# Will this change to a Trainium2 kernel pass its check?

The kernel runs 3 model parts in a row (unet, mamba780, pythia1b) on the 8 cores of one Trainium2 chip. It is written with Tile and Bass and kept as a source tree under src/, which a build step joins into one file. The check builds it, runs it in the instruction-level simulator with the race detector on, and compares the outputs with a reference. The source before the change passes.

## The change

~~~diff
--- a/src/unet/attend.py
+++ b/src/unet/attend.py
@@ -1,32 +1,35 @@
 from concourse import mybir
 from src.common import pe, softmax
 from src.common.tables import EXP, preload
-from src.unet import qkv
+from src.unet.qkv import Heads
 ALU = mybir.AluOpType
 UNITS = ((0, 0), (1, 0), (0, 1), (1, 1), (0, 2), (1, 2), (2, 0), (2, 1), (0, 3), (1, 3))
 SCORE, TURN, OUT, MIX = (0, 1, 2), (3, 4), (5, 6), 7
 N = len(UNITS)
+ON_DVE = (3, 5, 7, 9)
+ORDER = "V0 s0 s1 e0 s2 V1 e1 t0 V2 s3 e2 t1 V3 w0 Q e3 t2 s4 w1 A e4 t3 s5 w2 B e5 t4 w3 C s6 e6 t5 w4 s7 e7 t6 w5 s8 e8 t7 w6 s9 e9 t8 w7 t9 w8 w9"
 def run(k, n):
     nc, a = k.nc, k.arena
     T, A, V, bank, ident = nc.tensor, nc.scalar, nc.vector, a.bank, a["ident"]
-    kT, qT, kq3, q3, v = (a["un." + n] for n in ("kT", "qT", "kq3", "q3", "v"))
     p, pT, mix, total, nmax = (a["un." + n] for n in ("p", "pT", "mix", "sum", "nmax"))
     with k.sections.open("un.attend") as s:
         preload(k, EXP)
-        ready, rest = qkv.run(k, s, n)
-        s.act.hold(T, ready["qT"])
-        s.dve.hold(T, ready["kT"])
+        heads = Heads(k, s, n)
+        kT, qT, kq3, q3, v = heads.kT, heads.qT, heads.kq3, heads.q3, heads.v
         scored, highest, raised, turned, copied, mixed, scaled = ([0] * N for _ in range(7))
         def score(u):
             h, i = UNITS[u]
             if u >= 3:
                 s.act.hold(T, raised[u - 3])
             if h == 2:
-                s.aux.hold(T)
-                s.act.hold(T, ready["third"])
+                s.dve.hold(T, heads.shifted)
+            elif i < 2:
+                s.act.hold(T, heads.asked)
+                s.dve.hold(T, heads.keyed)
+            else:
+                s.dve.hold(T, heads.asked_rest)
             q, key = (q3[:, 128 * i : 128 * i + 128], kq3[0:64, :]) if h == 2 else (qT[64 * h : 64 * h + 64, 128 * i : 128 * i + 128], kT[64 * h : 64 * h + 64, :])
             scored[u] = s.pe.up(T.matmul(bank[SCORE[u % 3]][:, :], lhsT=q, rhs=key, start=True, stop=True))
-        def peak(u):
             s.pe.hold(V, scored[u])
             highest[u] = softmax.peak(nc, s, nmax[:, u : u + 1], bank[SCORE[u % 3]][:, :])
         def soften(u):
@@ -36,28 +39,29 @@
             raised[u] = softmax.power(nc, s, p[:, u % 3, :], bank[SCORE[u % 3]][:, :], nmax[:, u : u + 1], total[:, u : u + 1])
         def turn(u):
             s.act.hold(T, raised[u])
-            if u == 0:
-                s.dve.hold(T, ready["v"])
-                s.act.hold(T, ready["third"])
             if u >= 2:
-                s.act.hold(T, copied[u - 2])
+                line, count = copied[u - 2]
+                line.hold(T, count)
             half = a.half(TURN[u % 2])
             turned[u] = s.pe.up(pe.turn(T, half, (p[:, u % 3, 128 * r : 128 * r + 128] for r in range(4)), ident[:, :]))
-            s.pe.hold(A, turned[u])
+            line, e, copy = (s.dve, V, V.tensor_copy) if u in ON_DVE else (s.act, A, A.copy)
+            s.pe.hold(e, turned[u])
             if u >= 3:
-                s.pe.hold(A, mixed[u - 3])
-            copied[u] = s.act.up(A.copy(out=pT[:, u % 3, :], in_=half[:, 0:512]))
+                s.pe.hold(e, mixed[u - 3])
+            copied[u] = line, line.up(copy(out=pT[:, u % 3, :], in_=half[:, 0:512]))
         def weigh(u):
             h, i = UNITS[u]
-            s.act.hold(T, copied[u])
-            if u >= 2:
-                s.dve.hold(T, scaled[u - 2])
+            line, count = copied[u]
+            line.hold(T, count)
+            s.dve.hold(T, scaled[u - 2] if u >= 2 else heads.valued[3])
             out = bank[OUT[u % 2]][:, 0:64]
             mixed[u] = s.pe.up(pe.group(T, out, ((pT[:, u % 3, 128 * r : 128 * r + 128], v[:, r, 64 * h : 64 * h + 64]) for r in range(4))))
             s.act.hold(V, raised[u])
             softmax.inverse(nc, s, total[:, u : u + 1])
             s.pe.hold(V, mixed[u])
             scaled[u] = s.dve.up(V.tensor_scalar(out=mix[:, i, 64 * h : 64 * h + 64], in0=out, scalar1=total[:, u : u + 1], scalar2=None, op0=ALU.mult))
+            if u in after:
+                send(*after[u])
         def send(out, cols, tiles):
             s.dve.hold(T)
             half, n = a.half(MIX), out.shape[0]
@@ -66,28 +70,15 @@
             s.dve.done(out)
         pair, third = slice(0, 128), slice(128, 192)
         after = {3: (a["un.mixsa"], pair, (0, 1)), 5: (a["un.mixsb"], pair, (2,)), 7: (a["un.mixs3"], third, (0, 1)), 9: (a["un.mixsc"], pair, (3,))}
-        for u in (0, 1):
-            score(u)
-            peak(u)
-        soften(0)
-        ready["v"], ready["third"] = rest()
-        score(2)
-        peak(2)
-        for u in range(N + 1):
-            if u + 3 < N:
-                score(u + 3)
-                peak(u + 3)
-            if u + 1 < N:
-                soften(u + 1)
-            if u < N:
-                turn(u)
-            if u:
-                weigh(u - 1)
-                if u - 1 in after:
-                    send(*after[u - 1])
+        steps = {"s": score, "e": soften, "t": turn, "w": weigh, "V": heads.value}
+        pieces = {"Q": heads.rest, "A": lambda: heads.third(0), "B": lambda: heads.third(1), "C": heads.shift}
+        heads.first()
+        for step in ORDER.split():
+            pieces[step]() if step in pieces else steps[step[0]](int(step[1:]))
+        heads.owned()
         s.pe.owns(kT, qT, kq3, q3, v, ident)
-        s.act.owns(qT, kq3)
-        s.dve.owns(kT, v)
+        s.act.owns(qT)
+        s.dve.owns(kT, qT, kq3, q3, v)
         for c in (s.pe, s.act, s.dve):
             c.owns(p, pT, mix, total, nmax, *bank)
 
--- a/src/unet/norm.py
+++ b/src/unet/norm.py
@@ -81,18 +81,22 @@
         if on_act:
             return s.act, s.act.up(A.activation(out=out, in_=src, func=ACT.Silu if silu else ACT.Identity, bias=bias, scale=scale))
         return s.dve, s.dve.up(V.tensor_scalar(out=out, in0=src, scalar1=scale, scalar2=bias, op0=ALU.mult, op1=ALU.add))
-    for half, whole, parts in ((0, 3, ((3, 6), (6, 10))), (1, 0, ((0, 5), (5, 10)))):
-        for t in range(whole if silu else ROW):
-            done = affine(half, t, silu)
-            ready[half].append((s.act, edge()) if silu and t == 0 else done)
-        for lo, hi in parts if silu else ():
+    for t in range(0 if silu else ROW):
+        for half in (0, 1):
+            ready[half].append(affine(half, t, half and t % 3))
+    for half, whole, parts in ((0, 3, ((3, 6), (6, 10))), (1, 0, ((0, 5), (5, 10)))) if silu else ():
+        for t in range(whole):
+            done = affine(half, t, True)
+            ready[half].append(done if t else (s.act, edge()))
+        for lo, hi in parts:
             s.dve.hold(A, [affine(half, t, False)[1] for t in range(lo, hi)][-1])
             cols = H[:, lo:hi, PAD + 256 * half + half : PAD + 256 * half + 256]
             ready[half].extend([(s.act, s.act.up(A.activation(out=cols, in_=cols, func=ACT.Silu)))] * (hi - lo))
     every = [AB, H, *R[0], *R[1]]
     s.dve.owns(*every)
+    s.act.owns(AB, H, *R[not silu])
     if silu:
-        s.act.owns(AB, H, *R[0], mid)
+        s.act.owns(mid)
         s.dve.owns(mid)
     s.pe.owns(H)
     return ready
--- a/src/unet/plan.py
+++ b/src/unet/plan.py
@@ -5,7 +5,7 @@
         "vec", 0,
         ("un.g1", [80, 2], BF16), ("un.b1", [80, 2], BF16), ("un.g2", [80, 2], BF16), ("un.b2", [80, 2], BF16),
         ("un.g3", [80, 2], BF16), ("un.b3", [80, 2], BF16),
-        ("un.bq", [128, 1], BF16), ("un.bk", [128, 1], BF16), ("un.b3kq", [128, 1], BF16), ("un.colf", [128, 3], F32),
+        ("un.bq", [128, 1], BF16), ("un.bk", [128, 1], BF16), ("un.b3kq", [128, 1], BF16), ("un.colf", [128, 4], F32),
         ("un.cb1", [2, 160], BF16), ("un.cb2", [1, 160], BF16), ("un.bo", [1, 160], BF16), ("un.bv", [1, 192], BF16),
         ("un.st", [80, 4, 6], F32), ("un.mv", [80, 2], F32), ("un.gm", [80, 2], F32), ("un.ga", [80, 2], F32), ("un.var", [80, 1], F32), ("un.mid", [128, 5, 2], F32),
         *((f"un.ab{n}", [80, 4], F32) for n in "01"), *((f"un.AB{n}", [128, 5, 4], F32) for n in "01"),
--- a/src/unet/qkv.py
+++ b/src/unet/qkv.py
@@ -5,46 +5,56 @@
 from src.unet.config import EOF_SCALE, PAD, ROW
 ALU = mybir.AluOpType
 ACT = mybir.ActivationFunctionType
-def run(k, s, n):
-    nc, a = k.nc, k.arena
-    T, bank, A, V = nc.tensor, a.bank, nc.scalar, nc.vector
-    kT, qT, kq3, q3, v, col = a["un.kT"], a["un.qT"], a["un.kq3"], a["un.q3"], a["un.v"], a["un.colf"]
-    KQ3, KT, QT, VAL = bank[7], bank[0], bank[1], bank[2:6]
-    three, H, normed = ((KQ3, a["un.w3"]), (KT, a["un.wk2"]), (QT, a["un.wq2"])), a["un.H"], norm.apply(k, s, n, False)
-    def project(side, at_once):
-        made, order = [], [(n, t) for t in range(ROW) for n in range(3)]
-        for n, t in order if at_once else sorted(order):
-            acc, w = three[n]
-            line, count = normed[side][t]
-            if n == 0:
-                line.hold(T, count)
-            ins = T.matmul(acc[:, 256 * side : 256 * side + 256], lhsT=w[:, t, :], rhs=H[:, t, PAD + 256 * side : PAD + 256 * side + 256], start=t == 0, stop=t == ROW - 1)
-            if t == ROW - 1:
-                made.append(s.pe.up(ins))
-        return made
-    def value(i):
-        at = PAD + 128 * i
-        terms = [(a["ones"][0:1, 0:128], a["un.bv"][:, :])] + [(H[:, t, at : at + 128], a["un.wv2"][:, t, :]) for t in range(ROW)]
-        s.pe.hold(V, s.pe.up(group(T, VAL[i][:, 0:192], terms)))
-        return s.dve.up(V.tensor_copy(out=v[:, i, :], in_=VAL[i][:, 0:192]))
-    project(0, True)
-    value(0)
-    value(1)
-    made = project(1, False)
-    s.pe.hold(A, made[0])
-    s.act.up(A.activation(out=kq3[64:128, :], in_=KQ3[64:128, :], func=ACT.Identity, bias=col[64:128, 2:3], scale=EOF_SCALE))
-    s.pe.hold(V, made[1])
-    keyed = s.dve.up(V.tensor_scalar(out=kT[:, :], in0=KT[:, :], scalar1=col[:, 0:1], scalar2=None, op0=ALU.add))
-    s.pe.hold(A, made[2])
-    asked = s.act.up(A.activation(out=qT[:, :], in_=QT[:, :], func=ACT.Identity, bias=col[:, 1:2], scale=EOF_SCALE))
-    s.act.chain(A)
-    s.aux.up(A.dma_start(out=q3[:, :], in_=kq3[64:128, bass.ds(k.apid % 2 * 256, 256)]), 16)
-    s.pe.owns(a["un.wv2"], a["un.bv"], a["ones"], *(w for _, w in three))
-    s.act.owns(col)
-    s.aux.owns(kq3, q3)
-    s.dve.owns(col)
-    def rest():
-        last = [value(i) for i in (2, 3)][-1]
-        return last, s.act.up(A.activation(out=kq3[0:64, :], in_=KQ3[0:64, :], func=ACT.Identity, bias=col[0:64, 2:3], scale=1.0))
-    return {"qT": asked, "kT": keyed}, rest
+KEYS, FIRST, VALUE, REST = 3, 4, (5, 6), 7
+class Heads:
+    def __init__(self, k, s, n):
+        self.k, self.s, self.T, self.V, self.valued = k, s, k.nc.tensor, k.nc.vector, []
+        self.normed = norm.apply(k, s, n, False)
+        for name in ("kT", "qT", "kq3", "q3", "v", "H", "wk2", "wq2", "wv2", "w3", "colf"):
+            setattr(self, name, k.arena["un." + name])
+    def _times(self, out, w, first, last, tiles=range(ROW)):
+        for t in tiles:
+            ins = self.T.matmul(out, lhsT=w[:, t, :], rhs=self.H[:, t, PAD + first : PAD + last], start=t == 0, stop=t == ROW - 1)
+        return ins
+    def first(self):
+        k, s, A, col, bank = self.k, self.s, self.k.nc.scalar, self.colf, self.k.arena.bank
+        for t in range(ROW):
+            for half in (0, 1):
+                line, count = self.normed[half][t]
+                line.hold(self.T, count)
+            self._times(bank[KEYS][:, :], self.wk2, 0, 512, (t,))
+            ins = self._times(bank[FIRST][:, 0:256], self.wq2, 0, 256, (t,))
+        made = s.pe.up(ins)
+        s.pe.hold(A, made)
+        self.asked = s.act.up(A.activation(out=self.qT[:, 0:256], in_=bank[FIRST][:, 0:256], func=ACT.Identity, bias=col[:, 1:2], scale=EOF_SCALE))
+        s.pe.hold(self.V, made)
+        self.keyed = s.dve.up(self.V.tensor_scalar(out=self.kT[:, :], in0=bank[KEYS][:, :], scalar1=col[:, 0:1], scalar2=None, op0=ALU.add))
+    def value(self, i):
+        s, a, at, out = self.s, self.k.arena, PAD + 128 * i, self.k.arena.bank[VALUE[i % 2]][:, 0:192]
+        if i >= 2:
+            s.dve.hold(self.T, self.valued[i - 2])
+        terms = [(a["ones"][0:1, 0:128], a["un.bv"][:, :])] + [(self.H[:, t, at : at + 128], self.wv2[:, t, :]) for t in range(ROW)]
+        s.pe.hold(self.V, s.pe.up(group(self.T, out, terms)))
+        self.valued.append(s.dve.up(self.V.tensor_copy(out=self.v[:, i, :], in_=out)))
+    def rest(self):
+        s, acc = self.s, self.k.arena.bank[REST][:, 0:256]
+        s.pe.hold(self.V, s.pe.up(self._times(acc, self.wq2, 256, 512)))
+        self.asked_rest = s.dve.up(self.V.tensor_scalar(out=self.qT[:, 256:512], in0=acc, scalar1=EOF_SCALE, scalar2=self.colf[:, 1:2], op0=ALU.mult, op1=ALU.add))
+    def third(self, part):
+        s, acc, col = self.s, self.k.arena.bank[REST][:, :], self.colf
+        s.dve.hold(self.T, self.asked_rest)
+        ins = self._times(acc, self.w3, 0, 512, range(5 * part, 5 * part + 5))
+        if part:
+            s.pe.hold(self.V, s.pe.up(ins))
+            self.thirds = s.dve.up(self.V.tensor_scalar(out=self.kq3[:, :], in0=acc, scalar1=col[:, 3:4], scalar2=col[:, 2:3], op0=ALU.mult, op1=ALU.add))
+    def shift(self):
+        s, acc = self.s, self.k.arena.bank[REST]
+        s.dve.hold(self.T, self.thirds)
+        s.pe.hold(self.V, s.pe.up(self.T.matmul(acc[0:64, :], lhsT=self.k.arena["ident"][:, 64:128], rhs=self.kq3[:, :], start=True, stop=True)))
+        self.shifted = s.dve.up(self.V.tensor_copy(out=self.q3[:, :], in_=acc[0:64, bass.ds(self.k.vpid % 2 * 256, 256)]))
+    def owned(self):
+        s, a = self.s, self.k.arena
+        s.pe.owns(self.wv2, self.w3, self.wk2, self.wq2, a["un.bv"], a["ones"])
+        s.act.owns(self.colf)
+        s.dve.owns(self.colf)
 
--- a/src/unet/setup.py
+++ b/src/unet/setup.py
@@ -15,6 +15,8 @@
         s.dve.up(V.tensor_scalar_mul(col[:, 1:2], a["un.bq"][:, :], EOF_SCALE))
         s.dve.up(V.tensor_copy(out=col[0:64, 2:3], in_=kq[0:64, :]))
         s.dve.up(V.tensor_scalar_mul(col[64:128, 2:3], kq[64:128, :], EOF_SCALE))
+        s.dve.up(V.memset(col[0:64, 3:4], 1.0))
+        s.dve.up(V.memset(col[64:128, 3:4], EOF_SCALE))
         s.dve.owns(col, kq, a["un.bk"], a["un.bq"])
 def cut(k):
     nc, a = k.nc, k.arena
~~~

## Review

Nothing has been read yet. The change rewrites the head projections, the attention order and the vector constants. Which files does the source tree hold, so that sections, arena, norm and attend can be followed?

~~~text
$ wc -l src/*
    1 src/NAME
  206 src/build.py
   43 src/common/arena.py
    9 src/common/columns.py
   64 src/common/consts.py
   34 src/common/exchange.py
   14 src/common/kit.py
   18 src/common/norm.py
   50 src/common/order.py
    9 src/common/pe.py
   10 src/common/softmax.py
   28 src/common/stream.py
    4 src/common/tables.py
    9 src/common/warm.py
   16 src/main.py
   12 src/mamba/config.py
   77 src/mamba/decay.py
   36 src/mamba/layer.py
   29 src/mamba/load.py
   45 src/mamba/mix.py
   29 src/mamba/plan.py
   83 src/mamba/prep.py
  128 src/mamba/project.py
   43 src/mamba/rows.py
   37 src/mamba/setup.py
   54 src/mamba/tail.py
   62 src/pythia/attend.py
    8 src/pythia/config.py
   29 src/pythia/finish.py
   17 src/pythia/layer.py
   27 src/pythia/load.py
   46 src/pythia/mlp.py
   53 src/pythia/norm.py
   32 src/pythia/plan.py
   40 src/pythia/qkv.py
   49 src/pythia/setup.py
   85 src/schedule.py
   92 src/unet/attend.py
   11 src/unet/config.py
   51 src/unet/conv.py
   35 src/unet/layer.py
   45 src/unet/load.py
  139 src/unet/norm.py
   22 src/unet/out.py
   42 src/unet/plan.py
   49 src/unet/qkv.py
   30 src/unet/setup.py
 2052 total
~~~

The listing gave 47 files, with src/unet/attend.py at 92 lines and src/common/order.py at 50. What do the counters of src/common/order.py do for up, hold, chain, owns, done and aux?

~~~text
$ cat -n src/common/order.py | sed -n '1,50p'
1	from contextlib import contextmanager
2	SETS = 6
3	LINES = ("pe", "act", "dve", "pool", "aux")
4	def views(tensors):
5	    return [t[:] for t in {t.name: t for t in tensors}.values()]
6	class Count:
7	    def __init__(self, tc, name):
8	        self.sem, self.n, self.tensors, self.early = tc.alloc_semaphore(name), 0, [], {}
9	    def up(self, ins, by=1):
10	        ins.then_inc(self.sem, by)
11	        self.n += by
12	        return self.n
13	    def hold(self, engine, n=None):
14	        n = self.n if n is None else n
15	        if n > 0:
16	            engine.wait_ge(self.sem, n)
17	    def owns(self, *tensors):
18	        self.tensors += tensors
19	    def done(self, *tensors):
20	        self.early.setdefault(self.n, []).extend(tensors)
21	    def chain(self, engine):
22	        self.hold(engine)
23	class Section:
24	    def __init__(self, counts):
25	        for c in counts:
26	            c.n, c.tensors, c.early = 0, [], {}
27	        self.pe, self.act, self.dve, self.pool, self.aux = counts
28	        self.rows, self.values, self.sums = [], [], []
29	    def all_own(self, *tensors):
30	        for c in (self.pe, self.act, self.dve, self.pool, self.aux):
31	            if c.n:
32	                c.owns(*tensors)
33	class Sections:
34	    def __init__(self, tc):
35	        self.tc, self.turn = tc, 0
36	        self.sets = [[Count(tc, f"{line}{i}") for line in LINES] for i in range(SETS)]
37	    @contextmanager
38	    def open(self, name):
39	        counts = self.sets[self.turn % SETS]
40	        self.turn += 1
41	        done, s, nc = {}, Section(counts), self.tc.nc
42	        with self.tc.tile_critical(name=name, done=done):
43	            yield s
44	            for c, engine in zip(counts, (nc.tensor, nc.scalar, nc.vector, nc.gpsimd)):
45	                if c.n in c.early and c.tensors:
46	                    c.hold(engine)
47	                    c.up(engine.nop())
48	            for c in counts:
49	                for n, tensors in sorted({**c.early, **({c.n: c.early.get(c.n, []) + c.tensors} if c.n else {})}.items()):
50	                    done[(c.sem, n)] = views(tensors)
~~~

The listing gave src/unet/attend.py at 92 lines. What are the waits, banks and owns calls of the attention before the change, and which lines remain around the changed ones?

~~~text
$ cat -n src/unet/attend.py | sed -n '1,80p'
1	from concourse import mybir
2	from src.common import pe, softmax
3	from src.common.tables import EXP, preload
4	from src.unet import qkv
5	ALU = mybir.AluOpType
6	UNITS = ((0, 0), (1, 0), (0, 1), (1, 1), (0, 2), (1, 2), (2, 0), (2, 1), (0, 3), (1, 3))
7	SCORE, TURN, OUT, MIX = (0, 1, 2), (3, 4), (5, 6), 7
8	N = len(UNITS)
9	def run(k, n):
10	    nc, a = k.nc, k.arena
11	    T, A, V, bank, ident = nc.tensor, nc.scalar, nc.vector, a.bank, a["ident"]
12	    kT, qT, kq3, q3, v = (a["un." + n] for n in ("kT", "qT", "kq3", "q3", "v"))
13	    p, pT, mix, total, nmax = (a["un." + n] for n in ("p", "pT", "mix", "sum", "nmax"))
14	    with k.sections.open("un.attend") as s:
15	        preload(k, EXP)
16	        ready, rest = qkv.run(k, s, n)
17	        s.act.hold(T, ready["qT"])
18	        s.dve.hold(T, ready["kT"])
19	        scored, highest, raised, turned, copied, mixed, scaled = ([0] * N for _ in range(7))
20	        def score(u):
21	            h, i = UNITS[u]
22	            if u >= 3:
23	                s.act.hold(T, raised[u - 3])
24	            if h == 2:
25	                s.aux.hold(T)
26	                s.act.hold(T, ready["third"])
27	            q, key = (q3[:, 128 * i : 128 * i + 128], kq3[0:64, :]) if h == 2 else (qT[64 * h : 64 * h + 64, 128 * i : 128 * i + 128], kT[64 * h : 64 * h + 64, :])
28	            scored[u] = s.pe.up(T.matmul(bank[SCORE[u % 3]][:, :], lhsT=q, rhs=key, start=True, stop=True))
29	        def peak(u):
30	            s.pe.hold(V, scored[u])
31	            highest[u] = softmax.peak(nc, s, nmax[:, u : u + 1], bank[SCORE[u % 3]][:, :])
32	        def soften(u):
33	            s.dve.hold(A, highest[u])
34	            if u >= 3:
35	                s.pe.hold(A, turned[u - 3])
36	            raised[u] = softmax.power(nc, s, p[:, u % 3, :], bank[SCORE[u % 3]][:, :], nmax[:, u : u + 1], total[:, u : u + 1])
37	        def turn(u):
38	            s.act.hold(T, raised[u])
39	            if u == 0:
40	                s.dve.hold(T, ready["v"])
41	                s.act.hold(T, ready["third"])
42	            if u >= 2:
43	                s.act.hold(T, copied[u - 2])
44	            half = a.half(TURN[u % 2])
45	            turned[u] = s.pe.up(pe.turn(T, half, (p[:, u % 3, 128 * r : 128 * r + 128] for r in range(4)), ident[:, :]))
46	            s.pe.hold(A, turned[u])
47	            if u >= 3:
48	                s.pe.hold(A, mixed[u - 3])
49	            copied[u] = s.act.up(A.copy(out=pT[:, u % 3, :], in_=half[:, 0:512]))
50	        def weigh(u):
51	            h, i = UNITS[u]
52	            s.act.hold(T, copied[u])
53	            if u >= 2:
54	                s.dve.hold(T, scaled[u - 2])
55	            out = bank[OUT[u % 2]][:, 0:64]
56	            mixed[u] = s.pe.up(pe.group(T, out, ((pT[:, u % 3, 128 * r : 128 * r + 128], v[:, r, 64 * h : 64 * h + 64]) for r in range(4))))
57	            s.act.hold(V, raised[u])
58	            softmax.inverse(nc, s, total[:, u : u + 1])
59	            s.pe.hold(V, mixed[u])
60	            scaled[u] = s.dve.up(V.tensor_scalar(out=mix[:, i, 64 * h : 64 * h + 64], in0=out, scalar1=total[:, u : u + 1], scalar2=None, op0=ALU.mult))
61	        def send(out, cols, tiles):
62	            s.dve.hold(T)
63	            half, n = a.half(MIX), out.shape[0]
64	            s.pe.hold(V, s.pe.up(pe.turn(T, half, (mix[:, i, cols] for i in tiles), ident[:, :])))
65	            s.dve.up(V.tensor_copy(out=out[:, :], in_=half[0:n, 0 : 128 * len(tiles)]))
66	            s.dve.done(out)
67	        pair, third = slice(0, 128), slice(128, 192)
68	        after = {3: (a["un.mixsa"], pair, (0, 1)), 5: (a["un.mixsb"], pair, (2,)), 7: (a["un.mixs3"], third, (0, 1)), 9: (a["un.mixsc"], pair, (3,))}
69	        for u in (0, 1):
70	            score(u)
71	            peak(u)
72	        soften(0)
73	        ready["v"], ready["third"] = rest()
74	        score(2)
75	        peak(2)
76	        for u in range(N + 1):
77	            if u + 3 < N:
78	                score(u + 3)
79	                peak(u + 3)
80	            if u + 1 < N:
~~~

The listing gave src/unet/norm.py at 139 lines. In which order does the part for the attention emit its work, and on which counters does it record it?

~~~text
$ cat -n src/unet/norm.py | sed -n '1,80p'
1	from concourse import mybir
2	from src.common import pe
3	from src.common.tables import LOGS, preload
4	from src.common.warm import busy
5	from src.unet.config import EPS, HALF, PAD, ROW, TILES
6	ALU = mybir.AluOpType
7	ACT = mybir.ActivationFunctionType
8	TURN, MIX = (4, 5), 6
9	class Rows:
10	    def __init__(self, k, s, src, n):
11	        self.k, self.s, self.src, self.n, self.read = k, s, src, n, []
12	    def turn(self, i):
13	        k, s, nc, a = self.k, self.s, self.k.nc, self.k.arena
14	        half, at = a.half(TURN[i % 2]), 256 * (i // 2)
15	        if i >= 2:
16	            line, n = self.read[i - 2]
17	            line.hold(nc.tensor, n)
18	        for j in (0, 1):
19	            ins = pe.turn(nc.tensor, half, [self.src[:, i, j::2]], a["ident"][:, :], at=at + 128 * j)
20	        s.pe.hold(nc.vector, s.pe.up(ins))
21	        self.tile = half[0:HALF, at : at + 256]
22	        self.read.append((s.dve, s.dve.up(nc.vector.bn_stats(out=a["un.st"][:, i, :], in_=self.tile))))
23	    def send(self, i, on_act):
24	        self.turn(i)
25	        s, nc, hs = self.s, self.k.nc, self.k.arena[f"un.hs{self.n}{i}"]
26	        if on_act:
27	            s.dve.hold(nc.scalar)
28	        line, copy = (s.act, nc.scalar.copy) if on_act else (s.dve, nc.vector.tensor_copy)
29	        self.read[i] = line, line.up(copy(out=hs[:, :], in_=self.tile))
30	        line.done(hs)
31	    def affine(self, which):
32	        k, s, nc, a = self.k, self.s, self.k.nc, self.k.arena
33	        st, mv, ga, var = (a["un." + n] for n in ("st", "mv", "ga", "var"))
34	        gain, bias, ab, mix = a[f"un.g{which}"], a[f"un.b{which}"], a[f"un.ab{self.n}"], a.bank[MIX]
35	        dve, V, A = s.dve, nc.vector, nc.scalar
36	        dve.chain(V)
37	        dve.up(V.bn_aggr(out=mv[:, :], in_=st[:, :, :].rearrange("p a b -> p (a b)")))
38	        dve.chain(V)
39	        dve.up(V.scalar_tensor_tensor(out=mv[:, 1:2], in0=mv[:, 0:1], scalar=mv[:, 0:1], in1=mv[:, 1:2], op0=ALU.mult, op1=ALU.add))
40	        dve.hold(nc.tensor)
41	        s.pe.up(nc.tensor.matmul(mix[0:HALF, 0:2], lhsT=a["gmix"][:, :], rhs=mv[:, :], start=True, stop=True))
42	        s.pe.hold(V)
43	        gm = a["un.gm"]
44	        dve.up(V.tensor_copy(out=gm[:, :], in_=mix[0:HALF, 0:2]))
45	        dve.chain(V)
46	        mean = gm[:, 0:1]
47	        dve.up(V.scalar_tensor_tensor(out=var[:, :], in0=mean, scalar=mean, in1=gm[:, 1:2], op0=ALU.mult, op1=ALU.subtract, reverse1=True))
48	        dve.chain(V)
49	        dve.up(V.tensor_scalar(out=var[:, :], in0=var[:, :], scalar1=0.0, scalar2=EPS, op0=ALU.max, op1=ALU.add))
50	        dve.hold(A)
51	        s.act.up(A.activation(out=var[:, :], in_=var[:, :], func=ACT.Ln))
52	        s.act.chain(A)
53	        s.act.up(A.activation(out=var[:, :], in_=var[:, :], func=ACT.Exp, scale=-0.5))
54	        dve.up(V.tensor_scalar(out=ga[:, :], in0=gain[:, :], scalar1=mean, scalar2=None, op0=ALU.mult))
55	        dve.chain(V)
56	        s.act.hold(V)
57	        dve.up(V.tensor_scalar(out=ab[:, 0:2], in0=gain[:, :], scalar1=var[:, 0:1], scalar2=None, op0=ALU.mult))
58	        dve.up(V.scalar_tensor_tensor(out=ab[:, 2:4], in0=ga[:, :], scalar=var[:, 0:1], in1=bias[:, :], op0=ALU.mult, op1=ALU.subtract, reverse1=True))
59	        dve.done(ab)
60	        turned = [a.bank[b] for b in TURN]
61	        s.pe.owns(self.src, a["gmix"], a["ident"], mv, mix, *turned)
62	        s.act.owns(var)
63	        dve.owns(st, mv, gm, ga, var, gain, bias, mix, *turned)
64	def apply(k, s, n, silu):
65	    nc, a = k.nc, k.arena
66	    A, V, H, AB, mid = nc.scalar, nc.vector, a["un.H"], a[f"un.AB{n}"], a["un.mid"]
67	    R = [[a[f"un.R{n}{half}{j}"] for j in (0, 1)] for half in (0, 1)]
68	    ready = ([], [])
69	    def edge():
70	        for j in (0, 1):
71	            s.dve.up(V.tensor_tensor(out=mid[:, :, j : j + 1], in0=R[1][j][:, :, 0:1], in1=AB[:, :, j : j + 1], op=ALU.mult))
72	        s.dve.chain(V)
73	        s.dve.up(V.tensor_tensor(out=mid[:, :, :], in0=mid[:, :, :], in1=AB[:, :, 2:4], op=ALU.add))
74	        s.dve.hold(A)
75	        return s.act.up(A.activation(out=H[:, :, PAD + 256 : PAD + 257], in_=mid[:, :, :].rearrange("p g j -> p (g j)").unsqueeze(2), func=ACT.Silu))
76	    def affine(half, t, on_act):
77	        g, j = divmod(t, 2)
78	        first = half if silu else 0
79	        out, src = H[:, t, PAD + 256 * half + first : PAD + 256 * half + 256], R[half][j][:, g, first:256]
80	        scale, bias = AB[:, g, j : j + 1], AB[:, g, 2 + j : 3 + j]
~~~

The listing gave src/unet/norm.py at 139 lines. Which lines past 80 stand around the changed loops, and which owns calls close them?

~~~text
$ cat -n src/unet/norm.py | sed -n '80,139p'
80	        scale, bias = AB[:, g, j : j + 1], AB[:, g, 2 + j : 3 + j]
81	        if on_act:
82	            return s.act, s.act.up(A.activation(out=out, in_=src, func=ACT.Silu if silu else ACT.Identity, bias=bias, scale=scale))
83	        return s.dve, s.dve.up(V.tensor_scalar(out=out, in0=src, scalar1=scale, scalar2=bias, op0=ALU.mult, op1=ALU.add))
84	    for half, whole, parts in ((0, 3, ((3, 6), (6, 10))), (1, 0, ((0, 5), (5, 10)))):
85	        for t in range(whole if silu else ROW):
86	            done = affine(half, t, silu)
87	            ready[half].append((s.act, edge()) if silu and t == 0 else done)
88	        for lo, hi in parts if silu else ():
89	            s.dve.hold(A, [affine(half, t, False)[1] for t in range(lo, hi)][-1])
90	            cols = H[:, lo:hi, PAD + 256 * half + half : PAD + 256 * half + 256]
91	            ready[half].extend([(s.act, s.act.up(A.activation(out=cols, in_=cols, func=ACT.Silu)))] * (hi - lo))
92	    every = [AB, H, *R[0], *R[1]]
93	    s.dve.owns(*every)
94	    if silu:
95	        s.act.owns(AB, H, *R[0], mid)
96	        s.dve.owns(mid)
97	    s.pe.owns(H)
98	    return ready
99	def first(k, n):
100	    nc, a = k.nc, k.arena
101	    T, A, V, ident = nc.tensor, nc.scalar, nc.vector, a["ident"]
102	    with k.sections.open("un.norm1") as s:
103	        preload(k, LOGS)
104	        rows, made, freed = Rows(k, s, a["un.x"], n), {}, {}
105	        def turn(i, j):
106	            every, half = a[f"un.rows{i}"], a.half((2 * i + j) % 4)
107	            if i >= 2:
108	                line, count = freed[i - 2, j]
109	                line.hold(T, count)
110	            made[i, j] = s.pe.up(pe.turn(T, half, (every[:, 2 * g + j :: ROW] for g in range(ROW // 2)), ident[:, :]))
111	            s.pe.owns(every)
112	        def keep(i, j, on_act=False):
113	            R, src = a[f"un.R{n}{i // 2}{j}"], a.half((2 * i + j) % 4)[:, 0:640].rearrange("p (g c) -> p g c", g=ROW // 2)
114	            line, e, copy = (s.act, A, A.copy) if on_act else (s.dve, V, V.tensor_copy)
115	            s.pe.hold(e, made[i, j])
116	            freed[i, j] = line, line.up(copy(out=R[:, :, 128 * (i % 2) : 128 * (i % 2) + 128], in_=src))
117	            line.done(R)
118	        for i in range(TILES):
119	            rows.turn(i)
120	        turn(0, 0)
121	        keep(0, 0, True)
122	        turn(0, 1)
123	        rows.affine(1)
124	        turn(1, 0)
125	        keep(1, 0, True)
126	        turn(1, 1)
127	        busy(k, s, 4)
128	        keep(0, 1)
129	        turn(2, 0)
130	        keep(2, 0, True)
131	        keep(1, 1)
132	        turn(2, 1)
133	        keep(2, 1)
134	        busy(k, s, 4)
135	        for j in (0, 1):
136	            turn(3, j)
137	            keep(3, j)
138	        for line in (s.pe, s.act, s.dve):
139	            line.owns(*a.bank[0:4])
~~~

The listing gave src/unet/qkv.py at 49 lines. How does the version before the change order its writes to kT, qT, kq3, q3 and v?

~~~text
$ cat -n src/unet/qkv.py | sed -n '1,49p'
1	import concourse.bass as bass
2	from concourse import mybir
3	from src.common.pe import group
4	from src.unet import norm
5	from src.unet.config import EOF_SCALE, PAD, ROW
6	ALU = mybir.AluOpType
7	ACT = mybir.ActivationFunctionType
8	def run(k, s, n):
9	    nc, a = k.nc, k.arena
10	    T, bank, A, V = nc.tensor, a.bank, nc.scalar, nc.vector
11	    kT, qT, kq3, q3, v, col = a["un.kT"], a["un.qT"], a["un.kq3"], a["un.q3"], a["un.v"], a["un.colf"]
12	    KQ3, KT, QT, VAL = bank[7], bank[0], bank[1], bank[2:6]
13	    three, H, normed = ((KQ3, a["un.w3"]), (KT, a["un.wk2"]), (QT, a["un.wq2"])), a["un.H"], norm.apply(k, s, n, False)
14	    def project(side, at_once):
15	        made, order = [], [(n, t) for t in range(ROW) for n in range(3)]
16	        for n, t in order if at_once else sorted(order):
17	            acc, w = three[n]
18	            line, count = normed[side][t]
19	            if n == 0:
20	                line.hold(T, count)
21	            ins = T.matmul(acc[:, 256 * side : 256 * side + 256], lhsT=w[:, t, :], rhs=H[:, t, PAD + 256 * side : PAD + 256 * side + 256], start=t == 0, stop=t == ROW - 1)
22	            if t == ROW - 1:
23	                made.append(s.pe.up(ins))
24	        return made
25	    def value(i):
26	        at = PAD + 128 * i
27	        terms = [(a["ones"][0:1, 0:128], a["un.bv"][:, :])] + [(H[:, t, at : at + 128], a["un.wv2"][:, t, :]) for t in range(ROW)]
28	        s.pe.hold(V, s.pe.up(group(T, VAL[i][:, 0:192], terms)))
29	        return s.dve.up(V.tensor_copy(out=v[:, i, :], in_=VAL[i][:, 0:192]))
30	    project(0, True)
31	    value(0)
32	    value(1)
33	    made = project(1, False)
34	    s.pe.hold(A, made[0])
35	    s.act.up(A.activation(out=kq3[64:128, :], in_=KQ3[64:128, :], func=ACT.Identity, bias=col[64:128, 2:3], scale=EOF_SCALE))
36	    s.pe.hold(V, made[1])
37	    keyed = s.dve.up(V.tensor_scalar(out=kT[:, :], in0=KT[:, :], scalar1=col[:, 0:1], scalar2=None, op0=ALU.add))
38	    s.pe.hold(A, made[2])
39	    asked = s.act.up(A.activation(out=qT[:, :], in_=QT[:, :], func=ACT.Identity, bias=col[:, 1:2], scale=EOF_SCALE))
40	    s.act.chain(A)
41	    s.aux.up(A.dma_start(out=q3[:, :], in_=kq3[64:128, bass.ds(k.apid % 2 * 256, 256)]), 16)
42	    s.pe.owns(a["un.wv2"], a["un.bv"], a["ones"], *(w for _, w in three))
43	    s.act.owns(col)
44	    s.aux.owns(kq3, q3)
45	    s.dve.owns(col)
46	    def rest():
47	        last = [value(i) for i in (2, 3)][-1]
48	        return last, s.act.up(A.activation(out=kq3[0:64, :], in_=KQ3[0:64, :], func=ACT.Identity, bias=col[0:64, 2:3], scale=1.0))
49	    return {"qT": asked, "kT": keyed}, rest
~~~

Hazards: (1) bank 7 shared by send, rest, third and shift; at w3 send reads bank 7, then shift waits for thirds alone; (2) banks 3 to 6 reused; (3) owns and entry waits of ACT; (4) kq3 and q3 waits; (5) wait cycles in ORDER. Where does the library detect races, and for PSUM too?

~~~text
$ grep -rnE '[Rr]ace.?(detect|condition|check)|detect_race' lib/concourse
(library or docs, not printed)
~~~

The source shows that sections are opened through tile_critical (src/common/order.py line 42). The chip pages may state how a race is judged. What do the docs say about races, PSUM and critical sections?

~~~text
$ grep -rnE 'race|critical' docs
(library or docs, not printed)
~~~

The old send keeps bank 7 for itself after line 73 and each send waits for the full vector count (line 62). The library grep pointed to lib/concourse/race_detector.pyi but not to its rules. Which memories and engines does that detector cover?

~~~text
$ grep -rnE 'PSUM|psum|same engine|class |def |order' lib/concourse/race_detector.pyi
(library or docs, not printed)
~~~

docs/SKILL.md pointed to a section of a Tile page. What does that page say on entry waits, engines and the done list?

~~~text
$ grep -rnE 'tile_critical|done=' docs/trainium-docs/programming-models/02-tile.md
(library or docs, not printed)
~~~

The detector class at lib/concourse/race_detector.pyi lines 44 to 48 covers two engines on one PSUM bank quadrant, and the page grep pointed to docs/trainium-docs/programming-models/02-tile.md line 118 for section entry. What does an engine wait for on entry with done, and what happens for tiles left out?

~~~text
$ cat -n docs/trainium-docs/programming-models/02-tile.md | sed -n '116,165p'
(library or docs, not printed)
~~~

The Tile page showed that ordering one instruction of a section body after another is left to the kernel, and the detector stub has a class for unordered use of one bank quadrant by two engines. Bank 7 stays unordered between the send of unit 3 and shift. Does the run confirm it?

## Verdict

1. The change moves the third-head projection into ORDER, on REST = bank 7, which is also MIX, the bank of send. Before, bank 7 was read out by rest() ahead of the first send, and each send waits for the full vector count (src/unet/attend.py line 62).
2. ORDER runs B, e5, t4, w3, C. B records thirds. w3 calls send for unit 3: the tensor engine transposes into bank 7 and the vector engine copies half[0:128, 0:256] to un.mixsa.
3. C (shift) makes the tensor engine wait only for thirds, a count send's own wait already covered. Nothing waits for the copy; the matmul writes acc[0:64, :], in the same bank and overlapping the partitions and bytes that the copy reads. Tile does not order one instruction of the body after another. This fires.
4. Banks 3 and 4: score 0 waits for keyed and asked before turns 0 and 1. Banks 5 and 6: weigh waits for valued[3] or scaled[u-2]. Closed.
5. q3, kq3 and late qT: score waits for shifted or asked_rest. p and pT: waits on turned[u-3] and mixed[u-3] remain. Closed.
6. Owners: norm gives AB, H and R1 to ACT; attend gives DVE kT, qT, kq3, q3, v. Closed.
7. Each wait names a count emitted before it, so no cycle appears inside the section. Offsets by vpid in PSUM were not checked for refusal.

Forecast: data race.

## The check

~~~text
tile_stack_unet_mamba780_pythia1b.py: 45 modules, 1899 lines
E   concourse.bass_interp.WorkerRaceCondition: Worker process crashed during simulation: 1 (exit code 1), 2 (exit code 1), 3 (exit code 1), 4 (exit code 1), 5 (exit code 1), 6 (exit code 1), 7 (exit code 1), 8 (exit code 1)
E   Worker 1 raised bass_rust.PsumBankConflict: PSUM bank conflict (core 0): DVE READ(bank7) and the earlier PE WRITE(bank7) both use PSUM bank 7, partitions 0-31, and nothing orders them: the earlier instruction is PE instruction #526 and engine DVE is only synchronized with PE instructions through #525. Two engines may not access one 2048-byte PSUM bank within the same 32-partition quadrant at the same time, reads included and whether or not their bytes overlap (here partitions 0-63 on PE and 0-127 on DVE): the bank is one single-ported RAM per partition and the hardware does not arbitrate. On trn2 the NEFF runs to completion and NRT reports TRAINIUM_NC_ERROR_TYPE_PSUM_COLLISION (NRT_EXEC_COMPLETED_WITH_ERR, code 1004), a colliding read can return corrupted data and a colliding Activation or DVE write is mostly dropped; measured for every pairing of a PE write, an Activation read or write and a DVE read or write in one block, clean across quadrants and across banks. Order the two with a semaphore wait, or put them on different banks. (neuron-cc's scheduler fences such pairs, in a p
E   Prior Instruction I-1528 :  PE Matmult wait:S[dve2]>=35 out=[dt.float32@bank7_set:[[512, 64], [1, 512]]] in=[dt.bfloat16@timed_kernel/un_kq3_189_set:[[512, 128], [1, 512]], dt.bfloat16@timed_kernel/ident_102_set+64:[[128, 128], [1, 64]]] start_tensor_calc=True stop_tensor_calc=True tile_size=(128, 64) tile_position=(0, 0)  update:S[pe2]++1 layer=timed_kernel
E   Current Instruction I-1526 : DVE TensorCopy wait:S[pe2]>=26 out=[dt.bfloat16@timed_kernel/un_mixsa_195_set:[[256, 128], [1, 256]]] in=[dt.bfloat16@bank7_set:[[1024, 128], [1, 256]]]  update:S[dve2]++1 layer=timed_kernel
E   Prior WRITE AP: PhysicalAccessPattern(ap=[[512, 64], [1, 512]], offset=0, dtype=dt.float32, dynamic_ap_info=None, memref='bank7', memsetref='bank7_set', shape_register=None, bass_ap=None)
E   Current READ AP: PhysicalAccessPattern(ap=[[1024, 128], [1, 256]], offset=0, dtype=dt.bfloat16, dynamic_ap_info=None, memref='bank7', memsetref='bank7_set', shape_register=None, bass_ap=None)
E   Prior Instruction Traceback:
E     File "test_sim_stack_unet_mamba780_pythia1b.py", line 1161, in test_tile_stack_unet_mamba780_pythia1b
E       _rtest()
E     File "test_sim_stack_unet_mamba780_pythia1b.py", line 867, in test_tile_stack_unet_mamba780_pythia1b
E       _ret = tile_stack_unet_mamba780_pythia1b_kernel(tc, ins, outs)
E     File "src/main.py:16, in tile_stack_unet_mamba780_pythia1b_kernel
E       schedule__run(tc, ins, outs)
E     File "src/schedule.py:57, in schedule__run
E       unet_layer__attention(k)
E     File "src/unet/layer.py:25, in unet_layer__attention
E       unet_attend__run(k, 0)
E     File "src/unet/attend.py:77, in unet_attend__run
E       pieces[step]() if step in pieces else steps[step[0]](int(step[1:]))
E     File "src/unet/qkv.py:53, in shift
E       s.pe.hold(self.V, s.pe.up(self.T.matmul(acc[0:64, :], lhsT=self.k.arena["ident"][:, 64:128], rhs=self.kq3[:, :], start=True, stop=True)))
E   Current Instruction Traceback:
E     File "test_sim_stack_unet_mamba780_pythia1b.py", line 1161, in test_tile_stack_unet_mamba780_pythia1b
E       _rtest()
E     File "test_sim_stack_unet_mamba780_pythia1b.py", line 867, in test_tile_stack_unet_mamba780_pythia1b
E       _ret = tile_stack_unet_mamba780_pythia1b_kernel(tc, ins, outs)
E     File "src/main.py:16, in tile_stack_unet_mamba780_pythia1b_kernel
E       schedule__run(tc, ins, outs)
E     File "src/schedule.py:57, in schedule__run
E       unet_layer__attention(k)
E     File "src/unet/layer.py:25, in unet_layer__attention
E       unet_attend__run(k, 0)
E     File "src/unet/attend.py:77, in unet_attend__run
E       pieces[step]() if step in pieces else steps[step[0]](int(step[1:]))
E     File "src/unet/attend.py:64, in weigh
E       send(*after[u])
E     File "src/unet/attend.py:69, in send
E       s.dve.up(V.tensor_copy(out=out[:, :], in_=half[0:n, 0 : 128 * len(tiles)]))
E   (The other workers' errors are in this exception's `raised`, and on stderr.)
1 failed
~~~

## Finding the cause

The run confirmed the bank 7 race: PE instruction 526, the matmul of shift, against the vector copy of send, both in un.attend. The matmul waited for dve2 at 35 only. Does a wait for the full vector count in shift order the copy before the matmul and let the rest of the kernel pass?

The message names PE Matmult I-1528, the shift matmul of src/unet/qkv.py, writing bank 7 with a wait for dve2 >= 35, and DVE TensorCopy I-1526, the copy at src/unet/attend.py line 69, reading bank 7 with a wait for pe2 >= 26. REST in qkv.py and MIX in attend.py are both bank 7. ORDER places w3 before C, and w3 ends with the send of unit 3. That send's transposes write to bank 7 and its copy reads what they wrote; then shift has the tensor engine wait for self.thirds, the count of the earlier kq3 write in step B, before the send. The copy's own increment comes later, so nothing holds the matmul back. The new line s.dve.hold(self.T, self.thirds) in shift, together with that place in ORDER, set it off.

~~~diff
--- a/src/unet/qkv.py
+++ b/src/unet/qkv.py
@@ -49,7 +49,7 @@
             self.thirds = s.dve.up(self.V.tensor_scalar(out=self.kq3[:, :], in0=acc, scalar1=col[:, 3:4], scalar2=col[:, 2:3], op0=ALU.mult, op1=ALU.add))
     def shift(self):
         s, acc = self.s, self.k.arena.bank[REST]
-        s.dve.hold(self.T, self.thirds)
+        s.dve.hold(self.T)
         s.pe.hold(self.V, s.pe.up(self.T.matmul(acc[0:64, :], lhsT=self.k.arena["ident"][:, 64:128], rhs=self.kq3[:, :], start=True, stop=True)))
         self.shifted = s.dve.up(self.V.tensor_copy(out=self.q3[:, :], in_=acc[0:64, bass.ds(self.k.vpid % 2 * 256, 256)]))
     def owned(self):
~~~

The tensor engine then waits in shift for every vector increment emitted so far, including the copy of send, before it writes bank 7. Those increments depend on tensor work emitted earlier, so no cycle arises. The other hazards were closed on the lines read; the check likely passes, with matching outputs.

~~~text
tile_stack_unet_mamba780_pythia1b.py: 45 modules, 1899 lines
Relative error of output 0 in the simulator: 3.826e-03
Relative error of output 1 in the simulator: 5.786e-03
Relative error of output 2 in the simulator: 6.755e-03
1 passed
~~~

## Why

In the changed kernel, REST in src/unet/qkv.py and MIX in src/unet/attend.py are both bank 7. ORDER places w3 before C, so the send of unit 3 is emitted before shift. Its vector copy reads bank 7 into un.mixsa. The matmul of shift waited for self.thirds, printed as dve2 >= 35, a count recorded in step B, before that copy. The check raised PsumBankConflict between this matmul and this copy. With that one wait changed to s.dve.hold(self.T), whose count includes the copy, the check passed.

In un.attend, before the change and in the version that passed, the tensor engine reused bank 7 after waits that covered the last read of its old content; in the run that failed, the count awaited in shift was older than that read.

Read before the verdict: src/common/order.py:1-50, src/unet/attend.py:1-80, src/unet/norm.py:1-80, src/unet/norm.py:80-139, src/unet/qkv.py:1-49, docs/trainium-docs/programming-models/02-tile.md:116-165.
